# Will this change to a Trainium2 kernel pass its check?

The kernel runs 3 model parts in a row (ditl, mixerb, mamba370) on the 8 cores of one Trainium2 chip. It is written with Tile and Bass and kept as a source tree under src/, which a build step joins into one file. The check builds it, runs it in the instruction-level simulator with the race detector on, and compares the outputs with a reference. The source before the change passes.

## The change

~~~diff
--- a/src/ditl/attention.py
+++ b/src/ditl/attention.py
@@ -1,7 +1,7 @@
 from src.common import exchange
 from src.common.kit import ACT, ALU, AX, bf16, f32
 T_AT, A_AT = (1, 2, 4, 6), (3, 5, 7, 8)
-M_AT, C_AT, X_AT = (1, 2, 3, 5), (4, 6, 9, 10), (8, 12)
+M_AT, C_AT, X_AT = (1, 2, 3, 4), (7, 8, 11, 12), (10, 14)
 T_BANK = (4, 7)
 def scores(k, c, half):
     t, p = k.t, k.pe
@@ -14,8 +14,8 @@
         p.matmul(f32(k, u), lhsT=t.qT[hs, q0:q0 + 128], rhs=t.kT[hs, :], start=True, stop=True).then_inc(k.PE, 1)
     c.pe += 4
     c.scores = c.pe - 3
-def weigh(k, c, half, behind):
-    t, p, v, p0, a0, d0 = k.t, k.pe, k.dve, c.pe, c.act, c.dve
+def weigh(k, c, half, between, behind):
+    t, p, v, a0, d0 = k.t, k.pe, k.dve, c.act, c.dve
     g = lambda n: getattr(t, n + str(half))
     mx, sm, rc, mix, pr, pT = *(g(n) for n in ("mx", "sm", "rc", "mix")), t.pr, t.pT
     def maximum(u):
@@ -57,17 +57,21 @@
         k.pool.wait_ge(k.DVE, d0 + X_AT[i])
         exchange.scatter_tile(k, c, g("mixR")[:, i, :], mix[:, i, :], f"mix{half}{'ab'[i]}")
     for u in range(4):
+        maximum(u)
         exponential(u)
-    c.act = a0 + 4
+    c.act, c.dve = a0 + 4, d0 + 4
+    between(k, c)
     behind(k, c)
-    maximum(0), maximum(1), maximum(2), copied(0), maximum(3), copied(1), normalized(0), copied(2), copied(3), normalized(1)
+    p0 = c.pe
+    copied(0), copied(1), normalized(0), copied(2), copied(3), normalized(1)
     transposed(0), transposed(1), result(0), transposed(2), result(1), transposed(3), result(2), result(3)
-    c.pe, c.dve = p0 + 8, d0 + 12
+    c.pe, c.dve = p0 + 8, d0 + 14
     c.bank[0:4] = [(k.ACT, a0 + 1 + u) for u in range(4)]
-    c.bank[4], c.bank[7], c.bank[6] = (k.DVE, d0 + C_AT[2]), (k.DVE, d0 + C_AT[3]), (k.DVE, d0 + 12)
+    c.bank[4], c.bank[7], c.bank[6] = (k.DVE, d0 + C_AT[2]), (k.DVE, d0 + C_AT[3]), (k.DVE, d0 + 14)
 def prepare(k, c, half):
     t, p, v, a0, d0 = k.t, k.pe, k.dve, c.act, c.dve
     mx, sm = getattr(t, f"mx{half}"), getattr(t, f"sm{half}")
+    k.pe.wait_ge(k.ACT, c.qT0)
     scores(k, c, half)
     for u in range(4):
         v.wait_ge(k.PE, c.scores + u)
--- a/src/ditl/config.py
+++ b/src/ditl/config.py
@@ -4,8 +4,8 @@
 COND, BMA = 0, 8
 BQ, BK, BUP, BO, BDN, BMB = 0, 1, 2, 6, 14, 22
 GATE1, SHIFT2, SCALE2, GATE2 = 0, 8, 16, 24
-L_COND, L_X, L_WMA, L_WK, L_WQ, L_VB, L_PICK, L_WV, L_WMB, L_WO, L_WUP, L_WDN = 0, (1, 2, 3, 4), 5, 6, 7, 8, 9, 10, 11, 12, 13, 14
-ON_ACT = 3
+L_COND, L_X, L_WMA, L_WK, L_WQ, L_VB, L_WV, L_WMB, L_PICK, L_WO, L_WUP, L_WDN = 0, (1, 2, 3, 4), 5, 6, 7, 8, 9, 10, 11, 12, 13, 14
+ON_ACT = 5
 END = 15
 def rows(src, n=None):
     return src.rearrange("(n p) -> n p", p=128)
@@ -26,9 +26,9 @@
         [(t.wk[:], chunks(g("w_k")))],
         [(t.wq[:], chunks(g("w_q")))],
         vec + [(t.bv[:], rows(g("b_v")))],
-        [(t.pick[:, 16:32], t.id[:, bass.ds(pid * 16, 16)])],
         [(t.wv[:], chunks(g("w_v")))],
         [(t.wmB[:], wm[:, :, bass.ds(pid * 512 + 2048, 512)]), (t.vrowB2[:], rows(g("b_mod")[bass.ds(pid * 512 + 2048, 512)]))],
+        [(t.pick[:, 16:32], t.id[:, bass.ds(pid * 16, 16)])],
         [(t.wo[:], chunks(g("w_o")))],
         [(t.wup[:], chunks(g("w_up")))],
         [(t.wdn[:], chunks(g("w_down")))],
--- a/src/ditl/plan.py
+++ b/src/ditl/plan.py
@@ -10,7 +10,7 @@
     ("sg", [128, 8], F32), ("sc", [128, 8], BF16), ("mineA", [128, 2], F32), ("mA", [128, 8, 2], F32), ("mineB", [128, 4], F32), ("mB", [128, 8, 4], F32),
     ("g1", [128, 8], F32), ("st", [128, 4, 2, 6], F32), ("mv", [128, 4, 2], F32), ("ve", [128, 4], F32), ("rs", [128, 4], F32),
     ("mcols", [128, 6, 8], F32), ("mhl", [128, 2, 6, 8], BF16), ("mrows", [128, 6, 256], F32), ("pick", [128, 48], BF16),
-    ("qT", [128, 512], BF16), ("kT", [128, 512], BF16), ("val", [128, 4, 128], BF16),
+    ("bq8", [128, 1], F32), ("qT", [128, 512], BF16), ("kT", [128, 512], BF16), ("val", [128, 4, 128], BF16),
     ("pr", [128, 4, 512], BF16), ("pT", [128, 2, 2, 4, 128], BF16),
 ]
 def of_half(h):
--- a/src/ditl/qkv.py
+++ b/src/ditl/qkv.py
@@ -7,8 +7,10 @@
     k.dve.wait_ge(k.PE, at)
     k.dve.wait_ge(k.DVE, c.vcolB)
     k.dve.tensor_scalar(t.qT[:, half * 256:half * 256 + 256], f32(k, Q, 256), t.vcolB[:, cfg.BQ:cfg.BQ + 1], 0.125, ALU.add, ALU.mult).then_inc(k.DVE, 1)
-    c.dve = c.qT = c.dve + 1
-    c.bank[Q] = (k.DVE, c.dve)
+    k.dve.tensor_scalar(t.bq8[:], t.vcolB[:, cfg.BQ:cfg.BQ + 1], 0.125, None, ALU.mult).then_inc(k.DVE, 1)
+    c.qT, c.bq8 = c.dve + 1, c.dve + 2
+    c.dve += 2
+    c.bank[Q] = (k.DVE, c.qT)
 def keys_and_queries(k, c):
     t, p, p0, a0 = k.t, k.pe, c.pe, c.act
     p.wait_ge(*c.bank[K])
@@ -53,5 +55,9 @@
         mm = p.matmul(f32(k, Q, 256), lhsT=t.wq[:, kk, :], rhs=t.hT[:, kk, 0:256], start=kk == 0, stop=kk == 7)
     mm.then_inc(k.PE, 1)
     c.pe += 1
-    query_bias(k, c, 0, c.pe)
+    k.act.wait_ge(k.PE, c.pe)
+    k.act.wait_ge(k.DVE, c.bq8)
+    k.act.activation(t.qT[:, 0:256], f32(k, Q, 256), ACT.Identity, bias=t.bq8[:], scale=0.125).then_inc(k.ACT, 1)
+    c.act = c.qT0 = c.act + 1
+    c.bank[Q] = (k.ACT, c.act)
 
--- a/src/mixerb/token_mix.py
+++ b/src/mixerb/token_mix.py
@@ -24,18 +24,20 @@
         p.wait_ge(k.ACT, a0 + 1 + j)
         for i in range(2):
             for c0, n in PARTS:
-                mm = p.matmul(acc(i, c0, n), lhsT=wtd[:, j, i * 128:i * 128 + 128], rhs=t.tg[:, j, c0:c0 + n], start=False, stop=j == 2)
+                if j == 0:
+                    p.wait_ge(*c.bank[4 + 2 * i + (c0 > 0)])
+                mm = p.matmul(acc(i, c0, n), lhsT=wtd[:, j, i * 128:i * 128 + 128], rhs=t.tg[:, j, c0:c0 + n], start=j == 0, stop=j == 2)
             if j == 2 or i == 1:
                 mm.then_inc(k.PE, 1)
+    def residual():
+        p.wait_ge(x_arrival, exchange.ARRIVED)
+        for i in range(2):
+            for c0, n in PARTS:
+                q = c0 // 256
+                p.matmul(acc(i, c0, n), lhsT=t.id[:], rhs=tile(x, i)[:, q:q + n // 256, :], start=False, stop=False)
     wait(k, p, cfg.l_tok(b))
-    p.wait_ge(x_arrival, exchange.ARRIVED)
-    for i in range(2):
-        for c0, n in PARTS:
-            q = c0 // 256
-            p.wait_ge(*c.bank[4 + 2 * i + (c0 > 0)])
-            p.matmul(acc(i, c0, n), lhsT=t.id[:], rhs=tile(x, i)[:, q:q + n // 256, :], start=True, stop=False)
     p.wait_ge(getattr(k.X, f"th{b}"), exchange.ARRIVED)
-    up(0), up(1), up(2), down(0), down(1), down(2)
+    up(0), up(1), up(2), down(0), down(1), residual(), down(2)
     k.act.wait_ge(k.DVE, c.vcolM)
     for j in range(3):
         k.act.wait_ge(k.PE, p0 + UP_AT[j])
--- a/src/schedule.py
+++ b/src/schedule.py
@@ -25,16 +25,15 @@
     static = dcfg.loads(k, 0)
     k.at = stream.table([len(b) for b in static + mcfg.loads(k) + bcfg.loads(k, 0)])
     stream.issue(k, k.act, static, 0, dcfg.ON_ACT)
-    stream.issue(k, k.sp, static, dcfg.ON_ACT, dcfg.L_WMA)
     pid = k.sp.partition_id()
     bundles = dcfg.loads(k, pid) + mcfg.loads(k) + bcfg.loads(k, pid)
     def load(first, last, behind):
         k.sp.wait_ge(getattr(k.L, behind), LEFT)
         stream.issue(k, k.sp, bundles, first, last)
-    stream.issue(k, k.sp, bundles, dcfg.L_WMA, dcfg.L_PICK)
+    stream.issue(k, k.sp, bundles, dcfg.L_WMA, dcfg.L_WV)
     ditl_front(k, c)
     k.sp.wait_ge(k.DVE, c.ident)
-    load(dcfg.L_PICK, dcfg.L_WUP, "modA")
+    load(dcfg.L_WV, dcfg.L_WUP, "modA")
     load(dcfg.L_WUP, dcfg.END, "mix1b")
     ditl_back(k, c)
     k.sp.wait_ge(k.PE, c.mod_read)
@@ -81,26 +80,29 @@
     warm.spin(k, c, 2, 7)
     norm1.modulate(k, c)
     qkv.keys_and_queries(k, c)
-    mod.product(k, c, t.wmB, 4, dcfg.L_WMB, 7)
+    attention.scores(k, c, 1)
+    qkv.values(k, c)
+    mod.product(k, c, t.wmB, 4, dcfg.L_WMB, 4)
     c.mod_read = c.pe
+    attention.weigh(k, c, 1, second_modulation, qkv.copy_values)
+def second_modulation(k, c):
+    t = k.t
     mod.columns(k, c, dcfg.L_WMB, t.vrowB2[:], t.vcolB[:, 22:26], 5)
     k.dve.wait_ge(k.DVE, c.dve)
-    mod.send(k, c, t.mineB, t.mB, t.vcolB[:, dcfg.BMB:dcfg.BMB + 4], 7, c.mod_read, "modB")
-    attention.scores(k, c, 1)
-    qkv.values(k, c)
-    attention.weigh(k, c, 1, qkv.copy_values)
+    mod.send(k, c, t.mineB, t.mB, t.vcolB[:, dcfg.BMB:dcfg.BMB + 4], 4, c.mod_read, "modB")
 def ditl_back(k, c):
     bfold.constants(k, c)
+    warm.spin(k, c, 2, 5)
     oproj.own_rows(k, c, 1, 3)
     own = c.pe
+    mod.gathered(k, c)
     qkv.queries(k, c)
-    mod.gathered(k, c)
     mod.along_rows(k, c, mod.GATE1, 2)
     rows1 = (k.ACT, c.act)
     oproj.prepare(k, c, 1, 3, own, rows1)
     mod.along_rows(k, c, mod.SCALE2, 5)
-    warm.spin(k, c, 3, 7)
     oproj.emit(k, c, 1, 5, 3)
+    warm.spin(k, c, 3, 1)
     norm2.statistics(k, c, 1, 2)
     norm2.emit(k, c, 1, 2, 5)
     attention.prepare(k, c, 0)
@@ -117,10 +119,11 @@
     mlp.down(k, c, 1, 0, hid, (0, 1))
     mlp.down(k, c, 1, 1, hid, (4, 5))
     mfold.columns(k, c, 6)
-    mfold.token_rows(k, c, 0, 2)
     oproj.emit(k, c, 0, 7, 6)
     finish.emit(k, c, 1, 1)
     finish.send(k, c, 1)
+    mfold.token_rows(k, c, 0, 2)
+    warm.spin(k, c, 3, 4)
 def mixer(k, c):
     t = k.t
     x, sums, full, arrival = t.y01[:96, :], t.yss1[:96, :], t.y0f1, k.X.y01
@@ -133,17 +136,18 @@
             finish.prepare(k, c, 0)
             mfold.bias(k, c, 0, 5)
             mfold.gain(k, c, 0)
-            warm.spin(k, c, 6, 0)
+            warm.spin(k, c, 8, 0)
         else:
             mlp.down(k, c, 0, 0, c.hid0, (2, 3))
             bfold.vectors(k, c, 3)
             mfold.bias(k, c, 1, 5)
             mfold.gain(k, c, 1)
-            warm.spin(k, c, 4, 0)
         token_mix.emit(k, c, b, full, arrival)
         if b == 1:
             bfold.diagonals(k, c)
+        warm.spin(k, c, 7, 2)
         channel_norm.emit(k, c, b)
+        warm.spin(k, c, 2, 2)
         channel_mlp.emit(k, c, b)
         if b == 0:
             mlp.up(k, c, 0, (4, 5))
~~~

## Review

The diff reorders ditl_front, moves the second modulation into attention.weigh, and retimes loads in src/schedule.py. In the unchanged schedule, read from the top, in what order do ditl_front, ditl_back and the mixer run, and which banks do the calls of ditl_front name?

~~~text
$ cat -n src/schedule.py | sed -n '1,80p'
1	from src.common import setup, stream, warm
2	from src.common.arena import end_of
3	from src.common.exchange import ARRIVED, LEFT
4	from src.common.kit import ALU, start_counts
5	from src.ditl import attention, config as dcfg, finish, mlp, modulation as mod, norm1, norm2, oproj, plan as dplan, qkv
6	from src.mamba370 import config as bcfg, conv, decay, fold as bfold, gate, link, mix, out as bout, plan as bplan, rms
7	from src.mixerb import channel_mlp, channel_norm, config as mcfg, fold as mfold, plan as mplan, token_mix, token_norm
8	RA = (0, dplan.MODULATION)
9	RL = (0, bplan.LATE)
10	RT = (6144, mplan.ROWS)
11	R0 = (end_of(RA), setup.REGION + dplan.WEIGHTS + dplan.SMALL)
12	R1 = (end_of(R0), dplan.EARLY)
13	RM = (end_of(R0), mplan.ACTS)
14	R2 = (max(end_of(R1), end_of(RM)), dplan.of_half(1) + dplan.of_half(0))
15	R3 = (end_of(R2), dplan.RESULT + mplan.WEIGHTS + bplan.WEIGHTS)
16	RB = (R2[0], bplan.ACTS)
17	REGIONS = [RA, RL, RT, R0, R1, RM, R2, R3, RB]
18	ARRIVALS = ["modA", "modB", "mix1a", "mix1b", "mix0a", "mix0b", "h21", "h20", "rs1a", "rs1b", "rs0a", "rs0b", "y01", "y00",
19	            "th0", "th1", "c0a", "c0b", "c1a", "c1b", "xn0", "xn1", "xT", "ba", "bb", "y2"]
20	GATES = ["modA", "mix1b", "h21", "th0"]
21	def emit(k):
22	    c = start_counts(k)
23	    c.wcu = [0, 0]
24	    t = k.t
25	    static = dcfg.loads(k, 0)
26	    k.at = stream.table([len(b) for b in static + mcfg.loads(k) + bcfg.loads(k, 0)])
27	    stream.issue(k, k.act, static, 0, dcfg.ON_ACT)
28	    stream.issue(k, k.sp, static, dcfg.ON_ACT, dcfg.L_WMA)
29	    pid = k.sp.partition_id()
30	    bundles = dcfg.loads(k, pid) + mcfg.loads(k) + bcfg.loads(k, pid)
31	    def load(first, last, behind):
32	        k.sp.wait_ge(getattr(k.L, behind), LEFT)
33	        stream.issue(k, k.sp, bundles, first, last)
34	    stream.issue(k, k.sp, bundles, dcfg.L_WMA, dcfg.L_PICK)
35	    ditl_front(k, c)
36	    k.sp.wait_ge(k.DVE, c.ident)
37	    load(dcfg.L_PICK, dcfg.L_WUP, "modA")
38	    load(dcfg.L_WUP, dcfg.END, "mix1b")
39	    ditl_back(k, c)
40	    k.sp.wait_ge(k.PE, c.mod_read)
41	    load(mcfg.FIRST, mcfg.l_down(0), "h21")
42	    x = mixer(k, c)
43	    load(mcfg.l_down(0), len(bundles), "th0")
44	    mamba(k, c, x)
45	    e = k.pool
46	    for n in ("y01", "y00", "xn1", "y2"):
47	        e.wait_ge(getattr(k.X, n), ARRIVED)
48	    e.wait_ge(k.sent, c.sent)
49	    e.wait_ge(k.DVE, c.dve)
50	    e.wait_ge(k.ACT, c.act)
51	    e.wait_ge(k.PE, c.pe)
52	    e.nop().then_inc(k.end, 1)
53	    stored = {"y0f1": "y01", "y0f0": "y00", "y1f": "xn1", "y2f": "y2"}
54	    done = {(getattr(k.X, x), ARRIVED): [getattr(t, n)[:]] for n, x in stored.items()}
55	    done[(k.end, 1)] = [getattr(t, n)[:] for n in vars(t) if n not in stored] + [k.banks[:]]
56	    return done
57	def ditl_front(k, c):
58	    t = k.t
59	    setup.first(k, c)
60	    setup.rest(k, c)
61	    mod.silu_cond(k, c)
62	    norm1.stats_on_act(k, c, 0)
63	    norm1.stats(k, c, 1)
64	    g = c.pool
65	    norm1.stats(k, c, 2)
66	    mod.product(k, c, t.wmA, 2, dcfg.L_WMA, 4)
67	    at = c.pe
68	    mod.columns(k, c, dcfg.L_WMA, t.vrowA2[:], t.vcolA[:, 8:10], 5)
69	    k.dve.wait_ge(k.DVE, c.dve)
70	    mod.send(k, c, t.mineA, t.mA, t.vcolA[:, dcfg.BMA:dcfg.BMA + 2], 4, at, "modA")
71	    norm1.scale(k, c, 0, g - 1, ALU.add)
72	    warm.spin(k, c, 2, 7)
73	    norm1.scale(k, c, 1, g)
74	    warm.spin(k, c, 2, 7)
75	    norm1.stats(k, c, 3)
76	    norm1.scale(k, c, 2, g + 1)
77	    warm.spin(k, c, 3, 7)
78	    norm1.scale(k, c, 3, g + 2)
79	    mod.columns(k, c, dcfg.L_VB, t.vrowB[:], t.vcolB[:, 0:22], 5)
80	    c.vcolB = c.dve
~~~

Lines 57-80 show the front order, and mod.product naming bank 4 with mod.columns naming bank 5. The diff edits qkv.py, adds bq8 and splits c.qT into qT and qT0. Who writes qT, kT and val, on which engine, and behind which waits?

~~~text
$ cat -n src/ditl/qkv.py | sed -n '1,60p'
1	from src.common.kit import ACT, ALU, f32
2	from src.common.stream import wait
3	from src.ditl import config as cfg
4	K, V, Q = 4, 5, 6
5	def query_bias(k, c, half, at):
6	    t = k.t
7	    k.dve.wait_ge(k.PE, at)
8	    k.dve.wait_ge(k.DVE, c.vcolB)
9	    k.dve.tensor_scalar(t.qT[:, half * 256:half * 256 + 256], f32(k, Q, 256), t.vcolB[:, cfg.BQ:cfg.BQ + 1], 0.125, ALU.add, ALU.mult).then_inc(k.DVE, 1)
10	    c.dve = c.qT = c.dve + 1
11	    c.bank[Q] = (k.DVE, c.dve)
12	def keys_and_queries(k, c):
13	    t, p, p0, a0 = k.t, k.pe, c.pe, c.act
14	    p.wait_ge(*c.bank[K])
15	    p.wait_ge(*c.bank[Q])
16	    wait(k, p, cfg.L_WK)
17	    wait(k, p, cfg.L_WQ)
18	    for kk in range(8):
19	        p.wait_ge(k.DVE, c.hT + kk)
20	        mk = p.matmul(f32(k, K), lhsT=t.wk[:, kk, :], rhs=t.hT[:, kk, :], start=kk == 0, stop=kk == 7)
21	        mq = p.matmul(f32(k, Q, 256), lhsT=t.wq[:, kk, :], rhs=t.hT[:, kk, 256:512], start=kk == 0, stop=kk == 7)
22	    mk.then_inc(k.PE, 1)
23	    mq.then_inc(k.PE, 1)
24	    k.act.wait_ge(k.PE, p0 + 1)
25	    k.act.wait_ge(k.DVE, c.vcolB)
26	    k.act.activation(t.kT[:], f32(k, K), ACT.Identity, bias=t.vcolB[:, cfg.BK:cfg.BK + 1]).then_inc(k.ACT, 1)
27	    c.pe, c.act = p0 + 2, a0 + 1
28	    c.kT = a0 + 1
29	    c.bank[K] = (k.ACT, a0 + 1)
30	    query_bias(k, c, 1, p0 + 2)
31	def values(k, c):
32	    t, p = k.t, k.pe
33	    p.wait_ge(*c.bank[V])
34	    wait(k, p, cfg.L_WV)
35	    wait(k, p, cfg.L_VB)
36	    for tt in range(4):
37	        out = f32(k, V)[:, tt * 128:tt * 128 + 128]
38	        p.matmul(out, lhsT=t.ones[0:1, :], rhs=t.bv[:], start=tt == 0, stop=False)
39	        for kk in range(8):
40	            mm = p.matmul(out, lhsT=t.hT[:, kk, tt * 128:tt * 128 + 128], rhs=t.wv[:, kk, :], start=False, stop=kk == 7 and tt == 3)
41	    mm.then_inc(k.PE, 1)
42	    c.pe = c.values = c.pe + 1
43	def copy_values(k, c):
44	    t = k.t
45	    k.act.wait_ge(k.PE, c.values)
46	    k.act.copy(t.val[:].rearrange("p t c -> p (t c)"), f32(k, V)).then_inc(k.ACT, 1)
47	    c.act = c.val = c.act + 1
48	    c.bank[V] = (k.ACT, c.act)
49	def queries(k, c):
50	    t, p = k.t, k.pe
51	    p.wait_ge(*c.bank[Q])
52	    for kk in range(8):
53	        mm = p.matmul(f32(k, Q, 256), lhsT=t.wq[:, kk, :], rhs=t.hT[:, kk, 0:256], start=kk == 0, stop=kk == 7)
54	    mm.then_inc(k.PE, 1)
55	    c.pe += 1
56	    query_bias(k, c, 0, c.pe)
~~~

The diff's attention.py hunks need the code between them. Which waits stand in maximum, exponential, transposed, copied, normalized and result, and against which counts?

~~~text
$ cat -n src/ditl/attention.py | sed -n '1,80p'
1	from src.common import exchange
2	from src.common.kit import ACT, ALU, AX, bf16, f32
3	T_AT, A_AT = (1, 2, 4, 6), (3, 5, 7, 8)
4	M_AT, C_AT, X_AT = (1, 2, 3, 5), (4, 6, 9, 10), (8, 12)
5	T_BANK = (4, 7)
6	def scores(k, c, half):
7	    t, p = k.t, k.pe
8	    p.wait_ge(k.ACT, c.kT)
9	    p.wait_ge(k.DVE, c.qT)
10	    for u in range(4):
11	        i, hs = u // 2, slice(u % 2 * 64, u % 2 * 64 + 64)
12	        q0 = half * 256 + i * 128
13	        p.wait_ge(*c.bank[u])
14	        p.matmul(f32(k, u), lhsT=t.qT[hs, q0:q0 + 128], rhs=t.kT[hs, :], start=True, stop=True).then_inc(k.PE, 1)
15	    c.pe += 4
16	    c.scores = c.pe - 3
17	def weigh(k, c, half, behind):
18	    t, p, v, p0, a0, d0 = k.t, k.pe, k.dve, c.pe, c.act, c.dve
19	    g = lambda n: getattr(t, n + str(half))
20	    mx, sm, rc, mix, pr, pT = *(g(n) for n in ("mx", "sm", "rc", "mix")), t.pr, t.pT
21	    def maximum(u):
22	        v.wait_ge(k.PE, c.scores + u)
23	        v.tensor_reduce(mx[:, u:u + 1], f32(k, u), AX.X, ALU.max, negate=True).then_inc(k.DVE, 1)
24	    def exponential(u):
25	        k.act.wait_ge(k.DVE, d0 + M_AT[u])
26	        k.act.activation(pr[:, u, :], f32(k, u), ACT.Exp, bias=mx[:, u:u + 1], accum_out=sm[:, u:u + 1]).then_inc(k.ACT, 1)
27	    def transposed(u):
28	        p.wait_ge(k.ACT, a0 + 1 + u)
29	        p.wait_ge(*(c.bank[T_BANK[u]] if u < 2 else (k.DVE, d0 + C_AT[u - 2])))
30	        for kt in range(4):
31	            mm = p.transpose(bf16(k, T_BANK[u % 2])[:, kt * 128:kt * 128 + 128], pr[:, u, kt * 128:kt * 128 + 128], t.id[:])
32	        mm.then_inc(k.PE, 1)
33	    def copied(u):
34	        v.wait_ge(k.PE, p0 + T_AT[u])
35	        if u >= 2:
36	            v.wait_ge(k.PE, p0 + A_AT[u - 2])
37	        v.tensor_copy(pT[:, 0, u % 2].rearrange("p t c -> p (t c)"), bf16(k, T_BANK[u % 2], 512)).then_inc(k.DVE, 1)
38	    def result(u):
39	        if u == 0:
40	            p.wait_ge(k.ACT, c.val)
41	            p.wait_ge(*c.bank[6])
42	        p.wait_ge(k.DVE, d0 + C_AT[u])
43	        if u == 2:
44	            p.wait_ge(k.DVE, d0 + X_AT[0])
45	        hs = slice(u % 2 * 64, u % 2 * 64 + 64)
46	        for kt in range(4):
47	            mm = p.matmul(f32(k, 6)[:, u * 64:u * 64 + 64], lhsT=pT[:, 0, u % 2, kt, :], rhs=t.val[:, kt, hs], start=kt == 0, stop=kt == 3)
48	        mm.then_inc(k.PE, 1)
49	    def normalized(i):
50	        s = slice(2 * i, 2 * i + 2)
51	        v.wait_ge(k.ACT, a0 + 2 * i + 2)
52	        v.reciprocal(rc[:, s], sm[:, s]).then_inc(k.DVE, 1)
53	        v.wait_ge(k.DVE, d0 + X_AT[i] - 1)
54	        v.wait_ge(k.PE, p0 + A_AT[2 * i + 1])
55	        v.tensor_tensor(mix[:, i, :].rearrange("p (h e) -> p h e", h=2), f32(k, 6)[:, i * 128:i * 128 + 128].rearrange("p (h e) -> p h e", h=2),
56	                        rc[:, s].unsqueeze(2).to_broadcast([128, 2, 64]), ALU.mult).then_inc(k.DVE, 1)
57	        k.pool.wait_ge(k.DVE, d0 + X_AT[i])
58	        exchange.scatter_tile(k, c, g("mixR")[:, i, :], mix[:, i, :], f"mix{half}{'ab'[i]}")
59	    for u in range(4):
60	        exponential(u)
61	    c.act = a0 + 4
62	    behind(k, c)
63	    maximum(0), maximum(1), maximum(2), copied(0), maximum(3), copied(1), normalized(0), copied(2), copied(3), normalized(1)
64	    transposed(0), transposed(1), result(0), transposed(2), result(1), transposed(3), result(2), result(3)
65	    c.pe, c.dve = p0 + 8, d0 + 12
66	    c.bank[0:4] = [(k.ACT, a0 + 1 + u) for u in range(4)]
67	    c.bank[4], c.bank[7], c.bank[6] = (k.DVE, d0 + C_AT[2]), (k.DVE, d0 + C_AT[3]), (k.DVE, d0 + 12)
68	def prepare(k, c, half):
69	    t, p, v, a0, d0 = k.t, k.pe, k.dve, c.act, c.dve
70	    mx, sm = getattr(t, f"mx{half}"), getattr(t, f"sm{half}")
71	    scores(k, c, half)
72	    for u in range(4):
73	        v.wait_ge(k.PE, c.scores + u)
74	        v.tensor_reduce(mx[:, u:u + 1], f32(k, u), AX.X, ALU.max, negate=True).then_inc(k.DVE, 1)
75	        k.act.wait_ge(k.DVE, d0 + 1 + u)
76	        k.act.activation(t.pr[:, u, :], f32(k, u), ACT.Exp, bias=mx[:, u:u + 1], accum_out=sm[:, u:u + 1]).then_inc(k.ACT, 1)
77	        c.bank[u] = (k.ACT, a0 + 1 + u)
78	    c.act, c.dve = a0 + 4, d0 + 4
79	    c.early = (a0 + 1, c.pe + 1)
80	def transposes(k, c):
~~~

Lines 3-4 and 41-48 of src/ditl/qkv.py show V is bank 5, ACT copies it in copy_values, and c.bank[V] changes there alone in that file. The diff runs mod.columns with bank 5 before copy_values. Where is mod.columns defined and which lines pass it a bank?

~~~text
$ grep -rnE 'def (columns|product|send|gathered|along_rows|spin|f32|bf16|transpose_rows)\(|mod\.(columns|product|send)\(|query_bias|qT0|c\.qT|c\.mod_read' src
src/ditl/finish.py:20:def send(k, c, half):
src/ditl/attention.py:9:    p.wait_ge(k.DVE, c.qT)
src/ditl/qkv.py:5:def query_bias(k, c, half, at):
src/ditl/qkv.py:10:    c.dve = c.qT = c.dve + 1
src/ditl/qkv.py:30:    query_bias(k, c, 1, p0 + 2)
src/ditl/qkv.py:56:    query_bias(k, c, 0, c.pe)
src/ditl/modulation.py:22:def columns(k, c, load, src, dst, bank):
src/ditl/modulation.py:31:def product(k, c, w, n, load, bank):
src/ditl/modulation.py:40:def send(k, c, mine, every, bias, bank, at, name):
src/ditl/modulation.py:49:def gathered(k, c):
src/ditl/modulation.py:66:def along_rows(k, c, first, bank):
src/mixerb/channel_mlp.py:69:def send(k, c, b, out):
src/mixerb/fold.py:4:def columns(k, c, bank):
src/schedule.py:40:    k.sp.wait_ge(k.PE, c.mod_read)
src/schedule.py:66:    mod.product(k, c, t.wmA, 2, dcfg.L_WMA, 4)
src/schedule.py:68:    mod.columns(k, c, dcfg.L_WMA, t.vrowA2[:], t.vcolA[:, 8:10], 5)
src/schedule.py:70:    mod.send(k, c, t.mineA, t.mA, t.vcolA[:, dcfg.BMA:dcfg.BMA + 2], 4, at, "modA")
src/schedule.py:79:    mod.columns(k, c, dcfg.L_VB, t.vrowB[:], t.vcolB[:, 0:22], 5)
src/schedule.py:84:    mod.product(k, c, t.wmB, 4, dcfg.L_WMB, 7)
src/schedule.py:85:    c.mod_read = c.pe
src/schedule.py:86:    mod.columns(k, c, dcfg.L_WMB, t.vrowB2[:], t.vcolB[:, 22:26], 5)
src/schedule.py:88:    mod.send(k, c, t.mineB, t.mB, t.vcolB[:, dcfg.BMB:dcfg.BMB + 4], 7, c.mod_read, "modB")
src/common/warm.py:2:def spin(k, c, n, bank):
src/common/kit.py:16:def f32(k, b, n=512, p=128):
src/common/kit.py:18:def bf16(k, b, n=1024, p=128):
src/common/exchange.py:5:def send(k, c, out, src, name, **pattern):
src/mamba370/link.py:3:def product(k, c, bank):
~~~

The grep put mod.columns at src/ditl/modulation.py:22, with product and send after it, and bank 5 passed at schedule.py:68, 79 and 86. Which bytes of its bank does columns write and behind which waits, and how many DVE increments do columns and send make?

~~~text
$ cat -n src/ditl/modulation.py | sed -n '1,80p'
1	from src.common import exchange
2	from src.common.kit import ACT, ALU, bf16, f32
3	from src.common.stream import wait
4	from src.ditl import config as cfg
5	def silu_cond(k, c):
6	    t, p0, a0, d0 = k.t, c.pe, c.act, c.dve
7	    wait(k, k.pe, cfg.L_COND)
8	    k.pe.wait_ge(k.DVE, c.ident)
9	    k.pe.transpose(bf16(k, 5, 8), t.vrowA[:], t.id[:8, :8]).then_inc(k.PE, 1)
10	    k.dve.wait_ge(k.PE, p0 + 1)
11	    k.dve.tensor_copy(t.vcolA[:, 0:8], bf16(k, 5, 8)).then_inc(k.DVE, 1)
12	    cond = t.vcolA[:, cfg.COND:cfg.COND + 8]
13	    k.act.wait_ge(k.DVE, d0 + 1)
14	    k.act.activation(t.sg[:], cond, ACT.Tanh, scale=0.5).then_inc(k.ACT, 1)
15	    k.dve.wait_ge(k.ACT, a0 + 1)
16	    k.dve.tensor_scalar(t.sg[:], t.sg[:], 0.5, 0.5, ALU.mult, ALU.add).then_inc(k.DVE, 1)
17	    k.dve.wait_ge(k.DVE, d0 + 2)
18	    k.dve.tensor_tensor(t.sc[:], t.sg[:], cond, ALU.mult).then_inc(k.DVE, 1)
19	    c.pe, c.act, c.dve = p0 + 1, a0 + 1, d0 + 3
20	    c.sc = d0 + 3
21	    c.bank[5] = (k.DVE, d0 + 1)
22	def columns(k, c, load, src, dst, bank):
23	    n = src.shape[0]
24	    wait(k, k.pe, load)
25	    k.pe.wait_ge(*c.bank[bank])
26	    k.pe.transpose(bf16(k, bank, n), src, k.t.id[:n, :n]).then_inc(k.PE, 1)
27	    k.dve.wait_ge(k.PE, c.pe + 1)
28	    k.dve.tensor_copy(dst, bf16(k, bank, n)).then_inc(k.DVE, 1)
29	    c.pe, c.dve = c.pe + 1, c.dve + 1
30	    c.bank[bank] = (k.DVE, c.dve)
31	def product(k, c, w, n, load, bank):
32	    wait(k, k.pe, load)
33	    k.pe.wait_ge(k.DVE, c.sc)
34	    k.pe.wait_ge(*c.bank[bank])
35	    for m in range(n):
36	        for kk in range(8):
37	            mm = k.pe.matmul(f32(k, bank)[:, m:m + 1], lhsT=w[:, kk, m * 128:m * 128 + 128], rhs=k.t.sc[:, kk:kk + 1], start=kk == 0, stop=kk == 7)
38	    mm.then_inc(k.PE, 1)
39	    c.pe += 1
40	def send(k, c, mine, every, bias, bank, at, name):
41	    n = mine.shape[1]
42	    k.dve.wait_ge(k.PE, at)
43	    k.dve.tensor_tensor(mine[:], f32(k, bank, n), bias, ALU.add).then_inc(k.DVE, 1)
44	    c.dve += 1
45	    c.bank[bank] = (k.DVE, c.dve)
46	    k.pool.wait_ge(k.DVE, c.dve)
47	    exchange.gather_slots(k, c, every[:], mine[:], name)
48	GATE1, GATE1_BIAS, SCALE2, SHIFT2, GATE2, GATE2_BIAS = range(6)
49	def gathered(k, c):
50	    t, v, d0 = k.t, k.dve, c.dve
51	    mB = t.mB[:].rearrange("p r n -> p (r n)")
52	    at = lambda j: mB[:, j:j + 8]
53	    v.wait_ge(k.X.modB, exchange.ARRIVED)
54	    v.wait_ge(k.DVE, c.vcolB)
55	    v.tensor_copy(t.mcols[:, GATE1, :], at(cfg.GATE1)).then_inc(k.DVE, 1)
56	    v.tensor_tensor(t.mcols[:, GATE1_BIAS, :], at(cfg.GATE1), t.vcolB[:, cfg.BO:cfg.BO + 8], ALU.mult).then_inc(k.DVE, 1)
57	    v.tensor_scalar(t.mcols[:, SCALE2, :], at(cfg.SCALE2), 1.0, None, ALU.add).then_inc(k.DVE, 1)
58	    v.tensor_copy(t.mcols[:, SHIFT2, :], at(cfg.SHIFT2)).then_inc(k.DVE, 1)
59	    v.tensor_copy(t.mcols[:, GATE2, :], at(cfg.GATE2)).then_inc(k.DVE, 1)
60	    v.tensor_tensor(t.mcols[:, GATE2_BIAS, :], at(cfg.GATE2), t.vcolB[:, cfg.BDN:cfg.BDN + 8], ALU.mult).then_inc(k.DVE, 1)
61	    v.wait_ge(k.DVE, d0 + 6)
62	    v.tensor_copy(t.mhl[:, 0], t.mcols[:]).then_inc(k.DVE, 1)
63	    v.wait_ge(k.DVE, d0 + 7)
64	    v.tensor_tensor(t.mhl[:, 1], t.mcols[:], t.mhl[:, 0], ALU.subtract).then_inc(k.DVE, 1)
65	    c.dve = c.mcols = d0 + 8
66	def along_rows(k, c, first, bank):
67	    t = k.t
68	    k.pe.wait_ge(k.DVE, c.mcols)
69	    k.pe.wait_ge(*c.bank[bank])
70	    for n in range(2):
71	        for f in range(2):
72	            at = n * 256 + f * 128
73	            for term in range(2):
74	                for q in range(4):
75	                    col = t.mhl[:, term, first + n, 2 * q + f:2 * q + f + 1]
76	                    mm = k.pe.matmul(k.banks[32 * q:32 * q + 32, bank, at:at + 128], lhsT=col.to_broadcast([128, 32]), rhs=t.id[:], start=term == 0, stop=term == 1)
77	    mm.then_inc(k.PE, 1)
78	    c.pe += 1
79	    k.act.wait_ge(k.PE, c.pe)
80	    k.act.copy(t.mrows[:, first:first + 2, :].rearrange("p n c -> p (n c)"), f32(k, bank)).then_inc(k.ACT, 1)
~~~

Line 25 of modulation.py waits on c.bank[5], which values (qkv.py 31-42) leaves unchanged; line 26 writes the bank, and columns and send add one DVE count each. Do f32 and bf16 in kit.py map to one shared bank, and how do c.bank and the counts start?

~~~text
$ cat -n src/common/kit.py | sed -n '1,50p'
1	from types import SimpleNamespace
2	from concourse import mybir
3	F32, BF16 = mybir.dt.float32, mybir.dt.bfloat16
4	ALU, ACT, AX = mybir.AluOpType, mybir.ActivationFunctionType, mybir.AxisListType
5	HALVES = (1, 0)
6	def open_kit(tc, ins, t, banks, arrivals, gates):
7	    nc = tc.nc
8	    k = SimpleNamespace(tc=tc, nc=nc, ins=ins, t=t, banks=banks, pe=nc.tensor, act=nc.scalar, dve=nc.vector, pool=nc.gpsimd, sp=nc.sync)
9	    for n in ("PE", "ACT", "DVE", "POOL"):
10	        setattr(k, n, tc.alloc_semaphore("count_" + n.lower()))
11	    k.X = SimpleNamespace(**{n: tc.alloc_semaphore("x_" + n, fresh=True) for n in arrivals})
12	    k.L = SimpleNamespace(**{n: tc.alloc_semaphore("l_" + n) for n in gates})
13	    return k
14	def start_counts(k):
15	    return SimpleNamespace(pe=0, act=0, dve=0, pool=0, sent=0, bank=[(k.PE, 0)] * 8, rs=[0] * 8)
16	def f32(k, b, n=512, p=128):
17	    return k.banks[:p, b, :n]
18	def bf16(k, b, n=1024, p=128):
19	    return k.banks[:p, b, :].bitcast(BF16)[:, :n]
20	def wide(k, b, n):
21	    return k.banks[:, b:b + 2, :].rearrange("p b c -> p (b c)")[:, :n]
~~~

Lines 16-19 of kit.py show f32 and bf16 are views of one k.banks, and line 15 starts each bank at PE count 0. How is banks allocated in src/, and does any line there enable automatic ordering or the tile scheduling around it?

~~~text
$ grep -rnE 'banks\b.*(alloc|tile|psum|open_kit)|TileContext|tile_critical|critical|no_sync|open_kit|open_tiles|wait_release|psum|PSUM|def (wait|issue|table|alloc|place)\(' src
src/main.py:24:        k = kit.open_kit(tc, ins, t, banks, schedule.ARRIVALS, schedule.GATES)
src/main.py:27:        with tc.tile_critical(name="layers", done=done):
src/common/kit.py:6:def open_kit(tc, ins, t, banks, arrivals, gates):
src/common/arena.py:24:    with nc.sbuf_tensor("arena", [128, LIMIT - ORIGIN - 64], mybir.dt.uint8) as _, nc.psum_tensor("banks", [128, 8, 512], F32) as banks:
src/common/stream.py:4:def table(sizes):
src/common/stream.py:10:def issue(k, queue, bundles, first, last):
src/common/stream.py:18:def wait(k, engine, n):
src/build.py:181:    def place(name):
~~~

arena.py:24 makes banks one raw PSUM tensor and main.py:27 puts the layers in one tile_critical section, so ordering rests on the waits written out. The diff reorders loads and ON_ACT. Which semaphore and count does stream.wait use for each bundle, and can another bundle's increments reach it?

~~~text
$ cat -n src/common/stream.py | sed -n '1,40p'
1	RING = 14
2	def open_ring(k):
3	    return [k.tc.alloc_semaphore(f"ld{i}") for i in range(RING)]
4	def table(sizes):
5	    total, out = [0] * RING, []
6	    for n, m in enumerate(sizes):
7	        total[n % RING] += 16 * m
8	        out.append((n % RING, total[n % RING]))
9	    return out
10	def issue(k, queue, bundles, first, last):
11	    for n in range(first, last):
12	        slot, value = k.at[n]
13	        mine = 16 * len(bundles[n])
14	        if value > mine:
15	            queue.wait_ge(k.ld[slot], value - mine)
16	        for dst, src in bundles[n]:
17	            queue.dma_start(out=dst, in_=src).then_inc(k.ld[slot], 16)
18	def wait(k, engine, n):
19	    slot, value = k.at[n]
20	    engine.wait_ge(k.ld[slot], value)
~~~

stream.py 10-20 keep one ring slot per bundle, gated by the previous value of that slot, and bundles 0-13 have different slots, so the load reorder opens no shared count there. Which list of tiles in the plan does bq8 change?

~~~text
$ cat -n src/ditl/plan.py | sed -n '1,50p'
1	from src.common.kit import BF16, F32
2	MODULATION = [("wmA", [128, 8, 256], BF16), ("wmB", [128, 8, 512], BF16)]
3	WEIGHTS = [
4	    ("wq", [128, 8, 128], BF16), ("wk", [128, 8, 128], BF16),
5	    ("wv", [128, 8, 128], BF16), ("wo", [128, 8, 1024], BF16), ("wup", [128, 8, 512], BF16), ("wdn", [128, 4, 1024], BF16),
6	]
7	EARLY = [("x", [128, 4, 1024], BF16), ("xh", [128, 4, 1024], BF16), ("hT", [128, 8, 512], BF16)]
8	SMALL = [
9	    ("vrowA", [8, 128], BF16), ("vrowA2", [2, 128], BF16), ("vrowB", [22, 128], BF16), ("vrowB2", [4, 128], BF16), ("bv", [1, 128], BF16), ("vcolA", [128, 10], F32), ("vcolB", [128, 26], F32),
10	    ("sg", [128, 8], F32), ("sc", [128, 8], BF16), ("mineA", [128, 2], F32), ("mA", [128, 8, 2], F32), ("mineB", [128, 4], F32), ("mB", [128, 8, 4], F32),
11	    ("g1", [128, 8], F32), ("st", [128, 4, 2, 6], F32), ("mv", [128, 4, 2], F32), ("ve", [128, 4], F32), ("rs", [128, 4], F32),
12	    ("mcols", [128, 6, 8], F32), ("mhl", [128, 2, 6, 8], BF16), ("mrows", [128, 6, 256], F32), ("pick", [128, 48], BF16),
13	    ("qT", [128, 512], BF16), ("kT", [128, 512], BF16), ("val", [128, 4, 128], BF16),
14	    ("pr", [128, 4, 512], BF16), ("pT", [128, 2, 2, 4, 128], BF16),
15	]
16	def of_half(h):
17	    return [(n + str(h), s, d) for n, s, d in (
18	        ("mx", [128, 4], F32), ("sm", [128, 4], F32), ("rc", [128, 4], F32), ("mix", [128, 2, 128], BF16), ("mixR", [128, 2, 128], BF16),
19	        ("mixT", [128, 8, 32], BF16), ("xb", [128, 256], F32), ("x1", [128, 256], F32), ("xb2", [128, 256], F32), ("nss", [128, 3], F32), ("nsq", [128, 256], BF16),
20	        ("nvar", [128, 1], F32), ("nrs", [128, 1], F32), ("h2c", [128, 256], F32), ("h2n", [128, 256], BF16), ("h2T", [128, 8, 32], BF16),
21	        ("h2", [128, 8, 256], BF16), ("hid", [128, 4, 2, 128], BF16), ("part", [128, 2, 1024], BF16), ("recv", [128, 2, 1024], BF16),
22	        ("x2", [128, 256], F32), ("y0", [128, 256], BF16), ("yss", [128, 3], F32))]
23	RESULT = [("y0f1", [128, 8, 256], BF16), ("y0f0", [128, 8, 256], BF16)]
~~~

plan.py 8-15 list SMALL, into which the diff inserts the 4-byte bq8, and schedule.py:11 places SMALL in R0 with later regions chained by end_of. How does arena.py compute offsets and check the limit, and can the extra tile move one region into another?

~~~text
$ cat -n src/common/arena.py | sed -n '1,45p'
1	from contextlib import contextmanager
2	from types import SimpleNamespace
3	from concourse import mybir
4	from src.common.kit import F32
5	ORIGIN, LIMIT = 16512, 229344
6	SIZE = {"float32": 4, "bfloat16": 2}
7	def width(shape, dtype):
8	    n = SIZE[str(dtype).split(".")[-1]]
9	    for d in shape[1:]:
10	        n *= d
11	    return -(-n // 32) * 32
12	def end_of(region):
13	    base, items = region
14	    return base + sum(width(s, d) for _, s, d in items)
15	def lay(nc, t, region):
16	    at, items = region
17	    for name, shape, dtype in items:
18	        assert not hasattr(t, name), name
19	        assert ORIGIN + at + width(shape, dtype) <= LIMIT, name
20	        setattr(t, name, nc.alloc_sbuf_tensor_at(name, list(shape), dtype, offset=ORIGIN + at))
21	        at += width(shape, dtype)
22	@contextmanager
23	def open_arena(nc, regions):
24	    with nc.sbuf_tensor("arena", [128, LIMIT - ORIGIN - 64], mybir.dt.uint8) as _, nc.psum_tensor("banks", [128, 8, 512], F32) as banks:
25	        t = SimpleNamespace()
26	        for r in regions:
27	            lay(nc, t, r)
28	        yield t, banks
~~~

arena.py:11 rounds bq8 up to 32 bytes, and lines 14 and 21 chain regions and tiles with the same width, so R1, R2 and R3 move together; line 19 asserts the limit. Which tile lists of the other plans count toward the 212832 that line 5 permits?

~~~text
$ grep -rnE '^(WEIGHTS|ACTS|ROWS|REGION|LATE|EARLY)\b|^ +\("[A-Za-z0-9]+", \[|\], (F32|BF16)\)' src
src/ditl/plan.py:2:MODULATION = [("wmA", [128, 8, 256], BF16), ("wmB", [128, 8, 512], BF16)]
src/ditl/plan.py:3:WEIGHTS = [
src/ditl/plan.py:4:    ("wq", [128, 8, 128], BF16), ("wk", [128, 8, 128], BF16),
src/ditl/plan.py:5:    ("wv", [128, 8, 128], BF16), ("wo", [128, 8, 1024], BF16), ("wup", [128, 8, 512], BF16), ("wdn", [128, 4, 1024], BF16),
src/ditl/plan.py:7:EARLY = [("x", [128, 4, 1024], BF16), ("xh", [128, 4, 1024], BF16), ("hT", [128, 8, 512], BF16)]
src/ditl/plan.py:9:    ("vrowA", [8, 128], BF16), ("vrowA2", [2, 128], BF16), ("vrowB", [22, 128], BF16), ("vrowB2", [4, 128], BF16), ("bv", [1, 128], BF16), ("vcolA", [128, 10], F32), ("vcolB", [128, 26], F32),
src/ditl/plan.py:10:    ("sg", [128, 8], F32), ("sc", [128, 8], BF16), ("mineA", [128, 2], F32), ("mA", [128, 8, 2], F32), ("mineB", [128, 4], F32), ("mB", [128, 8, 4], F32),
src/ditl/plan.py:11:    ("g1", [128, 8], F32), ("st", [128, 4, 2, 6], F32), ("mv", [128, 4, 2], F32), ("ve", [128, 4], F32), ("rs", [128, 4], F32),
src/ditl/plan.py:12:    ("mcols", [128, 6, 8], F32), ("mhl", [128, 2, 6, 8], BF16), ("mrows", [128, 6, 256], F32), ("pick", [128, 48], BF16),
src/ditl/plan.py:13:    ("qT", [128, 512], BF16), ("kT", [128, 512], BF16), ("val", [128, 4, 128], BF16),
src/ditl/plan.py:14:    ("pr", [128, 4, 512], BF16), ("pT", [128, 2, 2, 4, 128], BF16),
src/ditl/plan.py:18:        ("mx", [128, 4], F32), ("sm", [128, 4], F32), ("rc", [128, 4], F32), ("mix", [128, 2, 128], BF16), ("mixR", [128, 2, 128], BF16),
src/ditl/plan.py:19:        ("mixT", [128, 8, 32], BF16), ("xb", [128, 256], F32), ("x1", [128, 256], F32), ("xb2", [128, 256], F32), ("nss", [128, 3], F32), ("nsq", [128, 256], BF16),
src/ditl/plan.py:20:        ("nvar", [128, 1], F32), ("nrs", [128, 1], F32), ("h2c", [128, 256], F32), ("h2n", [128, 256], BF16), ("h2T", [128, 8, 32], BF16),
src/ditl/plan.py:21:        ("h2", [128, 8, 256], BF16), ("hid", [128, 4, 2, 128], BF16), ("part", [128, 2, 1024], BF16), ("recv", [128, 2, 1024], BF16),
src/ditl/plan.py:22:        ("x2", [128, 256], F32), ("y0", [128, 256], BF16), ("yss", [128, 3], F32))]
src/ditl/plan.py:23:RESULT = [("y0f1", [128, 8, 256], BF16), ("y0f0", [128, 8, 256], BF16)]
src/mixerb/plan.py:4:        ("wtu", [128, 2, 384], BF16), ("wtd", [128, 3, 256], BF16), ("wcu", [128, 6, 384], BF16), ("wcd", [128, 3, 768], BF16),
src/mixerb/plan.py:5:        ("bcd", [1, 768], BF16), ("bcb", [128, 6], BF16), ("bupf", [128, 3], F32),
src/mixerb/plan.py:6:        ("tvar", [96, 1], F32), ("trs", [96, 1], F32), ("cst", [128, 2, 3, 6], F32),
src/mixerb/plan.py:7:        ("cmv", [128, 2, 2], F32), ("cve", [128, 2], F32), ("crs", [128, 2], F32), ("xn", [96, 256], BF16), ("xss", [96, 3], F32))]
src/mixerb/plan.py:8:WEIGHTS = of_block(0) + of_block(1) + [("vrowM", [40, 128], BF16), ("vcolM", [128, 40], F32), ("tgb", [96, 4, 256], BF16)]
src/mixerb/plan.py:9:ROWS = [("trow", [1, 4, 768], BF16)]
src/mixerb/plan.py:10:ACTS = [
src/mixerb/plan.py:11:    ("tsq", [96, 256], BF16), ("tmid", [96, 256], F32), ("th", [96, 256], BF16), ("hA", [128, 6, 256], BF16), ("xA", [128, 6, 256], BF16), ("tg", [128, 3, 768], BF16), ("x1b", [128, 2, 768], BF16),
src/mixerb/plan.py:12:    ("cxh", [128, 2, 768], BF16), ("chT", [128, 6, 2, 128], BF16), ("chid", [128, 2, 3, 128], BF16), ("cpart", [128, 2, 768], BF16), ("crecv", [128, 2, 768], BF16),
src/mixerb/plan.py:13:    ("y1f", [128, 6, 256], BF16),
src/common/arena.py:24:    with nc.sbuf_tensor("arena", [128, LIMIT - ORIGIN - 64], mybir.dt.uint8) as _, nc.psum_tensor("banks", [128, 8, 512], F32) as banks:
src/common/setup.py:2:REGION = [
src/common/setup.py:3:    ("one", [128, 128], F32), ("id32", [128, 128], F32), ("id", [128, 128], BF16), ("i8", [128, 128], BF16),
src/common/setup.py:4:    ("ones", [128, 128], BF16), ("sel", [128, 48], BF16), ("fold32", [128, 32], F32),
src/common/setup.py:5:    ("blk3", [128, 3, 32], F32), ("blk4", [128, 4, 32], F32), ("blkr", [128, 3, 32], F32), ("mhalf", [128, 4], F32),
src/common/setup.py:6:    ("zero", [128, 128], F32), ("mask32", [128, 128], F32), ("mask", [128, 128], BF16), ("junk", [128, 4], F32), ("epsr", [1, 132], F32),
src/common/exchange.py:2:ROWS = "R (S a) c -> S (R a) c"
src/mamba370/plan.py:3:WEIGHTS = [
src/mamba370/plan.py:4:    ("vrowS", [26, 128], BF16), ("vcolS", [128, 26], F32), ("wb", [128, 8, WIDTH], BF16),
src/mamba370/plan.py:5:    ("hb", [128, 3, 4], BF16), ("hbf", [128, 2, 4], F32), ("na", [128, 4], F32), ("skf", [128, 2], F32), ("dsk", [128, 2, 128], BF16),
src/mamba370/plan.py:6:    ("tri", [128, 256], BF16), ("uT", [128, 4, 260], BF16),
src/mamba370/plan.py:8:LATE = [("wo2", [128, 2, 1024], BF16), ("diag", [128, 4, 4, 128], BF16)]
src/mamba370/plan.py:9:ARRIVING = [("xT", [128, 8, 192], BF16), ("brecv", [128, 2, 1026], BF16), ("y2f", [128, 8, 256], BF16)]
(47 lines in all)
~~~

The printed tiles put R2 at 109152 bytes and its end at 155680 before the change, unless an unprinted list line adds more; R3 then needs 8192, 31968 and the mamba weights, so WIDTH decides the limit. Where does src/mamba370/plan.py take WIDTH from, and how large are its unprinted ACTS?

~~~text
$ cat -n src/mamba370/plan.py | sed -n '1,30p'
1	from src.common.kit import BF16, F32
2	from src.mamba370.config import WIDTH
3	WEIGHTS = [
4	    ("vrowS", [26, 128], BF16), ("vcolS", [128, 26], F32), ("wb", [128, 8, WIDTH], BF16),
5	    ("hb", [128, 3, 4], BF16), ("hbf", [128, 2, 4], F32), ("na", [128, 4], F32), ("skf", [128, 2], F32), ("dsk", [128, 2, 128], BF16),
6	    ("tri", [128, 256], BF16), ("uT", [128, 4, 260], BF16),
7	]
8	LATE = [("wo2", [128, 2, 1024], BF16), ("diag", [128, 4, 4, 128], BF16)]
9	ARRIVING = [("xT", [128, 8, 192], BF16), ("brecv", [128, 2, 1026], BF16), ("y2f", [128, 8, 256], BF16)]
10	ACTS = ARRIVING + [
11	    ("ysq1", [96, 256], BF16), ("yms", [96, 1], F32), ("yrs", [96, 1], F32), ("yxh", [96, 256], BF16), ("yxs", [128, 192], BF16),
12	    ("dT", [4, 256], F32), ("dz", [128, 2, 4], F32), ("da", [128, 2, 4], F32), ("dt", [128, 2, 4], F32), ("dth", [128, 2, 4], F32), ("aa", [128, 2, 4], F32),
13	    ("ahi", [128, 2, 4], BF16), ("alo", [128, 2, 4], BF16), ("nrun", [128, 2, 4], F32), ("D", [128, 4, 384], BF16), ("sg2", [128, 2, 256], F32),
14	    ("sT", [128, 4, 256], BF16), ("Gm", [128, 384], BF16), ("link", [128, 4, 384], BF16), ("vdt", [128, 2, 4, 64], BF16), ("gz", [128, 2, 256], BF16),
15	    ("yT", [128, 2, 256], BF16), ("ysq", [128, 2, 256], BF16), ("bpart", [128, 2, 1026], BF16), ("yr", [128, 256], BF16),
16	    ("bs2", [128, 4], F32), ("bro", [128, 1], F32), ("y2", [128, 256], BF16),
17	]
~~~

The last lines gave the mamba tile lists but import WIDTH from src/mamba370/config.py, so the SBUF limit stays open, as do the moved mixer warm spins and the race detector's own code, none of which was read. Bank 5 is settled by lines read: qkv.py 31-48 and modulation.py 22-30 leave the transpose and the copy unordered. Does the check report that conflict as a data race?

## Verdict

1. The change puts attention.scores and qkv.values before mod.product, and runs mod.columns (bank 5) inside weigh, before copy_values.
2. Before: schedule.py 84-88 ran columns on bank 5 first; modulation.py:30 recorded its DVE copy in c.bank[5], and values waited for it (qkv.py:33).
3. Now: values fills bank 5 (V, qkv.py:4) without updating c.bank[5]; qkv.py:48 updates it in copy_values, issued after columns. The wait at modulation.py:25 therefore tests the old vrowB count, which values already met. PE's transpose (line 26) overwrites the start of bank 5.
4. ACT's copy (qkv.py 45-46) reads the whole bank and waits for c.values, a PE count before that transpose. The four exponentials ahead of it wait for DVE maxima of scores, also earlier. Nothing orders transpose and copy; banks is one raw tensor (arena.py:24). This weighs most and should fire: whichever goes first, the pair is unordered, and val may take wrong bytes.
5. Closed: columns and send add two DVE counts (lines 28, 43), matching C_AT starting at 7; mod.send's bank 4 is recorded (line 45) before transposed(0) waits on it; ring slots 0-13 are distinct (stream.py 4-20); bq8 is waited for on ACT, and qT0 precedes the scores.
6. Open: the SBUF limit with bq8 (WIDTH unread) and the warm spins and residual order in the mixer; these weigh less.

Forecast: data race.

## The check

~~~text
tile_stack_ditl_mixerb_mamba370.py: 37 modules, 1641 lines
E   concourse.bass_interp.WorkerRaceCondition: Worker process crashed during simulation: 1 (exit code 1), 2 (exit code 1), 3 (exit code 1), 4 (exit code 1), 5 (exit code 1), 6 (exit code 1), 7 (exit code 1), 8 (exit code 1)
E   Worker 1 raised bass_rust.PsumBankConflict: PSUM bank conflict (core 0): Activation READ(banks) and the earlier PE WRITE(banks) both use PSUM bank 5, partitions 0-31, and nothing orders them: the earlier instruction is PE instruction #149 and engine Activation is only synchronized with PE instructions through #116. Two engines may not access one 2048-byte PSUM bank within the same 32-partition quadrant at the same time, reads included and whether or not their bytes overlap (here partitions 0-127 on PE and 0-127 on Activation): the bank is one single-ported RAM per partition and the hardware does not arbitrate. On trn2 the NEFF runs to completion and NRT reports TRAINIUM_NC_ERROR_TYPE_PSUM_COLLISION (NRT_EXEC_COMPLETED_WITH_ERR, code 1004), a colliding read can return corrupted data and a colliding Activation or DVE write is mostly dropped; measured for every pairing of a PE write, an Activation read or write and a DVE read or write in one block, clean across quadrants and across banks. Order the two with a semaphore wait, or put them on different banks. (neuron-cc's scheduler fen
E   Prior Instruction I-640 :  PE Matmult wait:S[count_dve]>=40 out=[dt.bfloat16@banks_set+5120:[[8192, 128], [1, 4]]] in=[dt.bfloat16@timed_kernel/id_101_set:[[128, 4], [1, 4]], dt.bfloat16@timed_kernel/vrowB2_124_set:[[128, 4], [1, 128]]] start_tensor_calc=True stop_tensor_calc=True is_transpose=True tile_size=(32, 128) tile_position=(0, 0)  update:S[count_pe]++1 layer=timed_kernel
E   Current Instruction I-649 : ACT TensorCopy wait:S[count_pe]>=15 out=[dt.bfloat16@timed_kernel/val_146_set:[[512, 128], [1, 512]]] in=[dt.float32@banks_set+2560:[[4096, 128], [1, 512]]]  update:S[count_act]++1 layer=timed_kernel
E   Prior WRITE AP: PhysicalAccessPattern(ap=[[8192, 128], [1, 4]], offset=5120, dtype=dt.bfloat16, dynamic_ap_info=None, memref='banks', memsetref='banks_set', shape_register=None, bass_ap=None)
E   Current READ AP: PhysicalAccessPattern(ap=[[4096, 128], [1, 512]], offset=2560, dtype=dt.float32, dynamic_ap_info=None, memref='banks', memsetref='banks_set', shape_register=None, bass_ap=None)
E   Prior Instruction Traceback:
E     File "test_sim_stack_ditl_mixerb_mamba370.py", line 1161, in test_tile_stack_ditl_mixerb_mamba370
E       _rtest()
E     File "test_sim_stack_ditl_mixerb_mamba370.py", line 867, in test_tile_stack_ditl_mixerb_mamba370
E       _ret = tile_stack_ditl_mixerb_mamba370_kernel(tc, ins, outs)
E     File "src/main.py:28, in tile_stack_ditl_mixerb_mamba370_kernel
E       done.update(schedule__emit(k))
E     File "src/schedule.py:34, in schedule__emit
E       schedule__ditl_front(k, c)
E     File "src/schedule.py:87, in schedule__ditl_front
E       ditl_attention__weigh(k, c, 1, schedule__second_modulation, ditl_qkv__copy_values)
E     File "src/ditl/attention.py:63, in ditl_attention__weigh
E       between(k, c)
E     File "src/schedule.py:90, in schedule__second_modulation
E       ditl_modulation__columns(k, c, ditl_config__L_WMB, t.vrowB2[:], t.vcolB[:, 22:26], 5)
E     File "src/ditl/modulation.py:26, in ditl_modulation__columns
E       k.pe.transpose(common_kit__bf16(k, bank, n), src, k.t.id[:n, :n]).then_inc(k.PE, 1)
E   Current Instruction Traceback:
E     File "test_sim_stack_ditl_mixerb_mamba370.py", line 1161, in test_tile_stack_ditl_mixerb_mamba370
E       _rtest()
E     File "test_sim_stack_ditl_mixerb_mamba370.py", line 867, in test_tile_stack_ditl_mixerb_mamba370
E       _ret = tile_stack_ditl_mixerb_mamba370_kernel(tc, ins, outs)
E     File "src/main.py:28, in tile_stack_ditl_mixerb_mamba370_kernel
E       done.update(schedule__emit(k))
E     File "src/schedule.py:34, in schedule__emit
E       schedule__ditl_front(k, c)
E     File "src/schedule.py:87, in schedule__ditl_front
E       ditl_attention__weigh(k, c, 1, schedule__second_modulation, ditl_qkv__copy_values)
E     File "src/ditl/attention.py:64, in ditl_attention__weigh
E       behind(k, c)
E     File "src/ditl/qkv.py:48, in ditl_qkv__copy_values
E       k.act.copy(t.val[:].rearrange("p t c -> p (t c)"), common_kit__f32(k, ditl_qkv__V)).then_inc(k.ACT, 1)
E   (The other workers' errors are in this exception's `raised`, and on stderr.)
1 failed
~~~

## Finding the cause

The check reports a PSUM bank conflict and names the PE transpose through modulation.py:26 and the ACT copy at qkv.py's copy_values on bank 5 as unordered. Bank 7 is a candidate for the transpose, since T_BANK uses it only after columns. Which lines of src/ditl use or record bank 7?

~~~text
$ grep -rnE 'c\.bank\[|\b7\)$|\(k, 7|BANK|, 7\b.*bank' src
src/ditl/norm1.py:37:    k.pe.wait_ge(*c.bank[n])
src/ditl/norm1.py:44:    c.bank[n] = (k.ACT, c.act)
src/ditl/norm2.py:12:    p.wait_ge(*c.bank[bt])
src/ditl/norm2.py:20:    c.bank[bt] = (k.ACT, c.act)
src/ditl/mlp.py:12:        p.wait_ge(*(c.bank[b] if m < 2 else (k.ACT, a0 + m - 1)))
src/ditl/mlp.py:14:            mm = p.matmul(f32(k, b, 256), lhsT=t.wup[:, j, m * 128:m * 128 + 128], rhs=h2[:, :, j * 32:j * 32 + 32], start=j == 0, stop=j == 7)
src/ditl/mlp.py:21:    c.bank[banks[0]], c.bank[banks[1]] = (k.ACT, a0 + 3), (k.ACT, a0 + 4)
src/ditl/mlp.py:27:        p.wait_ge(*c.bank[b])
src/ditl/mlp.py:39:    c.bank[banks[0]], c.bank[banks[1]] = (k.ACT, c.act), (k.DVE, c.dve)
src/ditl/finish.py:19:    c.bank[bank] = (k.DVE, d0 + 1)
src/ditl/attention.py:5:T_BANK = (4, 7)
src/ditl/attention.py:13:        p.wait_ge(*c.bank[u])
src/ditl/attention.py:29:        p.wait_ge(*(c.bank[T_BANK[u]] if u < 2 else (k.DVE, d0 + C_AT[u - 2])))
src/ditl/attention.py:31:            mm = p.transpose(bf16(k, T_BANK[u % 2])[:, kt * 128:kt * 128 + 128], pr[:, u, kt * 128:kt * 128 + 128], t.id[:])
src/ditl/attention.py:37:        v.tensor_copy(pT[:, 0, u % 2].rearrange("p t c -> p (t c)"), bf16(k, T_BANK[u % 2], 512)).then_inc(k.DVE, 1)
src/ditl/attention.py:41:            p.wait_ge(*c.bank[6])
src/ditl/attention.py:69:    c.bank[0:4] = [(k.ACT, a0 + 1 + u) for u in range(4)]
src/ditl/attention.py:70:    c.bank[4], c.bank[7], c.bank[6] = (k.DVE, d0 + C_AT[2]), (k.DVE, d0 + C_AT[3]), (k.DVE, d0 + 14)
src/ditl/attention.py:81:        c.bank[u] = (k.ACT, a0 + 1 + u)
src/ditl/attention.py:87:        p.wait_ge(*c.bank[T_BANK[b]])
src/ditl/attention.py:91:                mm = p.transpose(bf16(k, T_BANK[b])[:, (u % 2) * 512 + kt * 128:(u % 2) * 512 + kt * 128 + 128], k.t.pr[:, u, kt * 128:kt * 128 + 128], k.t.id[:])
src/ditl/attention.py:100:        v.tensor_copy(t.pT[:, i].rearrange("p u t c -> p (u t c)"), bf16(k, T_BANK[i])).then_inc(k.DVE, 1)
src/ditl/attention.py:102:        c.bank[T_BANK[i]] = (k.DVE, d0 + 2 * i + 1)
src/ditl/attention.py:103:    p.wait_ge(*c.bank[6])
src/ditl/attention.py:119:    c.bank[6] = (k.DVE, c.dve)
src/ditl/qkv.py:13:    c.bank[Q] = (k.DVE, c.qT)
src/ditl/qkv.py:16:    p.wait_ge(*c.bank[K])
src/ditl/qkv.py:17:    p.wait_ge(*c.bank[Q])
src/ditl/qkv.py:22:        mk = p.matmul(f32(k, K), lhsT=t.wk[:, kk, :], rhs=t.hT[:, kk, :], start=kk == 0, stop=kk == 7)
src/ditl/qkv.py:23:        mq = p.matmul(f32(k, Q, 256), lhsT=t.wq[:, kk, :], rhs=t.hT[:, kk, 256:512], start=kk == 0, stop=kk == 7)
src/ditl/qkv.py:31:    c.bank[K] = (k.ACT, a0 + 1)
src/ditl/qkv.py:35:    p.wait_ge(*c.bank[V])
src/ditl/qkv.py:50:    c.bank[V] = (k.ACT, c.act)
src/ditl/qkv.py:53:    p.wait_ge(*c.bank[Q])
src/ditl/qkv.py:55:        mm = p.matmul(f32(k, Q, 256), lhsT=t.wq[:, kk, :], rhs=t.hT[:, kk, 0:256], start=kk == 0, stop=kk == 7)
src/ditl/qkv.py:62:    c.bank[Q] = (k.ACT, c.act)
src/ditl/modulation.py:21:    c.bank[5] = (k.DVE, d0 + 1)
src/ditl/modulation.py:25:    k.pe.wait_ge(*c.bank[bank])
src/ditl/modulation.py:30:    c.bank[bank] = (k.DVE, c.dve)
src/ditl/modulation.py:34:    k.pe.wait_ge(*c.bank[bank])
(116 lines in all)
~~~

The grep shows bank 7 recorded at attention.py:70 and read through T_BANK, while norm1.py 37-44 use bank n, an argument of norm1.scale. Which banks does norm1.scale write and read, and does it leave a reader of bank 7 behind?

~~~text
$ cat -n src/ditl/norm1.py | sed -n '20,75p'
20	    x, scratch = t.x[:, cfg.TILES[n], :], t.xh[:, cfg.TILES[n], :]
21	    wait(k, k.act, cfg.L_X[n])
22	    k.act.activation(scratch, x, ACT.Copy, accum_out=t.st[:, n, 0, 0:1]).then_inc(k.ACT, 1)
23	    v.wait_ge(k.ACT, a0 + 1)
24	    v.tensor_scalar(t.mv[:, n, 0:1], t.st[:, n, 0, 0:1], -1.0 / 1024, None, ALU.mult).then_inc(k.DVE, 1)
25	    k.act.wait_ge(k.DVE, d0 + 1)
26	    k.act.activation(scratch, x, ACT.Square, bias=t.mv[:, n, 0:1], accum_out=t.st[:, n, 0, 1:2]).then_inc(k.ACT, 1)
27	    v.wait_ge(k.ACT, a0 + 2)
28	    v.tensor_scalar(t.ve[:, n:n + 1], t.st[:, n, 0, 1:2], 1.0 / 1024, cfg.EPS, ALU.mult, ALU.add).then_inc(k.DVE, 1)
29	    k.pool.wait_ge(k.DVE, d0 + 2)
30	    k.pool.tensor_tensor(t.rs[:, n:n + 1], t.ve[:, n:n + 1], t.mhalf[:, 0:1], ALU.pow).then_inc(k.POOL, 1)
31	    c.act, c.dve, c.pool = a0 + 2, d0 + 2, c.pool + 1
32	def scale(k, c, n, at, centre=ALU.subtract):
33	    t, v, tt = k.t, k.dve, cfg.TILES[n]
34	    v.wait_ge(k.POOL, at)
35	    v.tensor_scalar(t.xh[:, tt, :], t.x[:, tt, :], t.mv[:, n, 0:1], t.rs[:, n:n + 1], centre, ALU.mult).then_inc(k.DVE, 1)
36	    k.pe.wait_ge(k.DVE, c.dve + 1)
37	    k.pe.wait_ge(*c.bank[n])
38	    for kk in range(8):
39	        mm = k.pe.transpose(bf16(k, n)[:, kk * 128:kk * 128 + 128], t.xh[:, tt, kk * 128:kk * 128 + 128], t.id[:])
40	    mm.then_inc(k.PE, 1)
41	    k.act.wait_ge(k.PE, c.pe + 1)
42	    k.act.copy(t.hT[:, :, tt * 128:tt * 128 + 128], bf16(k, n).rearrange("p (k t) -> p k t", k=8)).then_inc(k.ACT, 1)
43	    c.dve, c.pe, c.act = c.dve + 1, c.pe + 1, c.act + 1
44	    c.bank[n] = (k.ACT, c.act)
45	def modulate(k, c):
46	    t, v, d0 = k.t, k.dve, c.dve
47	    mA = t.mA[:].rearrange("p r n -> p (r n)")
48	    v.wait_ge(k.X.modA, exchange.ARRIVED)
49	    v.tensor_scalar(t.g1[:], mA[:, 8:16], 1.0, None, ALU.add).then_inc(k.DVE, 1)
50	    v.wait_ge(k.DVE, d0 + 1)
51	    v.wait_ge(k.ACT, c.act)
52	    for kk in range(8):
53	        v.tensor_scalar(t.hT[:, kk, :], t.hT[:, kk, :], t.g1[:, kk:kk + 1], mA[:, kk:kk + 1], ALU.mult, ALU.add).then_inc(k.DVE, 1)
54	    c.dve = d0 + 9
55	    c.hT = d0 + 2
~~~

For the warm spins that schedule.py places on bank 7 before keys_and_queries: does spin in warm.py wait on c.bank, count on PE, and leave anything that reads the bank?

~~~text
$ cat -n src/common/warm.py | sed -n '1,12p'
1	from src.common.kit import f32
2	def spin(k, c, n, bank):
3	    k.pe.wait_ge(*c.bank[bank])
4	    k.pe.wait_ge(k.DVE, c.ident)
5	    for _ in range(n):
6	        k.pe.matmul(f32(k, bank), lhsT=k.t.id[:], rhs=k.t.ones[:].unsqueeze(1).to_broadcast([128, 4, 128]), start=True, stop=True)
~~~

The lines read show norm1.scale using c.bank[n] with n 0-3 in this front, and spin only writing its bank from PE, with no count. Bank 7 thus has no reader pending there in the lines read. The patch moves the second modulation's columns call to bank 7; does the check then pass, or name another conflict?

The message names PE's transpose of vrowB2 and ACT's copy into val, both on PSUM bank 5; ACT is synchronized with PE only through #116, and the transpose is #149. The change issues qkv.values, which fills bank 5, before second_modulation in src/schedule.py, which still passes bank 5 to mod.columns. The wait at src/ditl/modulation.py:25 reads a c.bank[5] that values does not update; copy_values in src/ditl/qkv.py updates it, and weigh calls it after columns. The transpose therefore overwrites the first bytes of the values with no wait for their reader, and the copy waits for c.values, an earlier PE count. Before the change, columns preceded values, which waited for its DVE copy.

~~~diff
--- a/src/schedule.py
+++ b/src/schedule.py
@@ -87,7 +87,7 @@
     attention.weigh(k, c, 1, second_modulation, qkv.copy_values)
 def second_modulation(k, c):
     t = k.t
-    mod.columns(k, c, dcfg.L_WMB, t.vrowB2[:], t.vcolB[:, 22:26], 5)
+    mod.columns(k, c, dcfg.L_WMB, t.vrowB2[:], t.vcolB[:, 22:26], 7)
     k.dve.wait_ge(k.DVE, c.dve)
     mod.send(k, c, t.mineB, t.mB, t.vcolB[:, dcfg.BMB:dcfg.BMB + 4], 4, c.mod_read, "modB")
 def ditl_back(k, c):
~~~

The bank 5 conflict should vanish: PE writes bank 7 for vrowB2, DVE copies it, and transposed(1) waits for that copy through c.bank[7]. DVE counts stay as they are, so C_AT and X_AT still hold. The check likely passes; the mixer's moved warm spins remain the less certain part.

~~~text
tile_stack_ditl_mixerb_mamba370.py: 37 modules, 1641 lines
Relative error of output 0 in the simulator: 2.310e-03
Relative error of output 1 in the simulator: 5.215e-03
Relative error of output 2 in the simulator: 6.860e-03
1 passed
~~~

## Why

The change issues qkv.values, which fills PSUM bank 5, before second_modulation in src/schedule.py passes bank 5 to mod.columns. values leaves c.bank[5] unchanged; copy_values records ACT's read there, but weigh calls it after columns. The wait at src/ditl/modulation.py:25 thus tests an older count, and the copy into val waits for c.values, a PE count before the transpose of vrowB2. The check named that transpose and copy on bank 5 as unordered; with bank 7 in that one call and nothing else altered, it passed. A wait added on bank 5 was not run.

The transpose of vrowB2 on bank 5, issued between values and copy_values, failed; on bank 5 before values, as in the source before the change, and on bank 7 between the two, it passed.

Read before the verdict: src/schedule.py:1-80, src/ditl/qkv.py:1-60, src/ditl/attention.py:1-80, src/ditl/modulation.py:1-80, src/common/kit.py:1-50, src/common/stream.py:1-40, src/ditl/plan.py:1-50, src/common/arena.py:1-45, src/mamba370/plan.py:1-30.
